# Will this change to a Trainium2 kernel pass its check?

The kernel runs 3 model parts in a row (swinl, vae, smol135) on the 8 cores of one Trainium2 chip. It is written with Tile and Bass and kept as a source tree under src/, which a build step joins into one file. The check builds it, runs it in the instruction-level simulator with the race detector on, and compares the outputs with a reference. The source before the change passes.

## The change

~~~diff
--- a/src/common/stream.py
+++ b/src/common/stream.py
@@ -1,6 +1,9 @@
-RING = 10
+RING = 4
 def rings(m):
     return [[m.tc.alloc_semaphore(f"stream{r}{k}") for k in range(RING)] for r in "ab"]
+def cut(t, view, src, pieces):
+    n = view.shape[1] // pieces
+    return [(t, view[:, n * k : n * k + n], src[:, n * k : n * k + n]) for k in range(pieces)]
 def send(m, ring, loads, first=0, small=(), sem=None):
     q, each = m.nc.sync, -(-len(small) // max(len(loads), 1))
     for n, (_, out, src) in enumerate(loads):
@@ -10,8 +13,9 @@
         q.dma_start(out=out, in_=src).then_inc(ring[i % RING], 16)
         for _, out, src in small[each * n : each * n + each]:
             q.dma_start(out=out, in_=src).then_inc(sem, 16)
-def landed(engine, ring, i):
-    engine.wait_ge(ring[i % RING], 16 * (i // RING + 1))
+def landed(engine, ring, *loads):
+    for i in loads:
+        engine.wait_ge(ring[i % RING], 16 * (i // RING + 1))
 def finished(ring, loads):
     done = {}
     for i, (t, _, _) in enumerate(loads):
--- a/src/smol135/attn.py
+++ b/src/smol135/attn.py
@@ -1,6 +1,7 @@
 from src.common.api import ALU, COPY, EXP, X, XY, ds
+from src.common import stream
 from src.common.order import whole
-from src.smol135 import rms
+from src.smol135 import plan, rms
 from src.smol135.config import BLOCKS, FEATS, HEADS, PAIRS
 COLS = 6
 QK, V_ = ((1, 0, 384), (2, 384, 768)), (3, 768, 960)
@@ -100,12 +101,15 @@
         if t % 6 == 0:
             P.wait_ge(l.act, act + 1 + t // 6)
         if t == BLOCKS:
-            P.wait_ge(l.dve, dve + 1)
+            P.wait_ge(l.dve, dve + 2)
             P.matmul(m.bank[4][:, 32:50], lhsT=m.c.ones32[:], rhs=d.es[:], start=True, stop=True).then_inc(l.pe, 1)
         for j in range(PAIRS):
             lhs = d.vn[:, j, t, :] if t < BLOCKS else d.vnew[:, j % 3, :, :].rearrange("p c i -> p (c i)")
             i = P.matmul(m.bank[3][:, COLS * j : COLS * j + COLS], lhsT=lhs, rhs=d.e[:, t, COLS * j : COLS * j + COLS], start=t + j == 0, stop=t == BLOCKS, skip_group_check=True)
     i.then_inc(l.pe, 1)
+    stream.landed(V, m.rings[1], *plan.WO)
+    V.tensor_copy(d.wo[64:128, :, :], d.wo[0:64, :, :]).then_inc(l.dve, 1)
+    dve += 1
     V.wait_ge(l.act, act + 2)
     V.tensor_reduce(out=d.es[:], in_=d.e[:].rearrange("p t (j c) -> p j t c", c=2), axis=XY, op=ALU.add).then_inc(l.dve, 1)
     V.wait_ge(l.pe, pe + 1)
@@ -132,6 +136,9 @@
     d, l = m.d, m.lanes[2]
     done = {}
     with m.tc.tile_critical(name="decode_attn", done=done):
+        loads = plan.weights(m, 1)
+        m.nc.sync.wait_ge(l.dve, 1)
+        stream.send(m, m.rings[1], loads)
         tokens(m, l)
         as4 = lambda t: t.rearrange("p (r f b) -> p r f b", r=1, b=2)
         rms.run(m, l, 0, d.x[:].unsqueeze(1), "smol135_g_a", as4(d.h[:, 0:10]), pe=0, act=0, dve=2)
@@ -141,8 +148,9 @@
         scores(m, l, pe=6, dve=17)
         softmax(m, l, pe=8, act=3, dve=21)
         mix(m, l, pe=10, act=3, dve=26)
-        out(m, l, pe=12, dve=31)
+        out(m, l, pe=12, dve=32)
+        done |= stream.finished(m.rings[1], loads)
         done[l.act, 5] = whole([d.r, m.c.eps, m.bank[0], d.raw, d.sc, d.e, m.bank[1], m.bank[2]])
-        done[l.dve, 32] = whole([d.every, d.x, d.sq, d.t, d.r, d.h, m.c.vec[1], d.raw, d.swap, d.vnew, d.qa, d.rt, d.qr, d.kr, d.sc, m.c.newmask, d.nx, d.mx, d.m18, d.dg, d.mb, m.c.tab32, d.e, d.es, d.rec, d.rs2, m.c.sel, d.un, d.mix, d.x1, *m.bank])
+        done[l.dve, 33] = whole([d.wo, d.every, d.x, d.sq, d.t, d.r, d.h, m.c.vec[1], d.raw, d.swap, d.vnew, d.qa, d.rt, d.qr, d.kr, d.sc, m.c.newmask, d.nx, d.mx, d.m18, d.dg, d.mb, m.c.tab32, d.e, d.es, d.rec, d.rs2, m.c.sel, d.un, d.mix, d.x1, *m.bank])
         done[l.pe, 13] = whole([m.c.ones, m.c.ones32, d.sq, d.h, d.w3, d.raw, d.swap, m.c.tab16, d.kr, d.qr, d.kt, d.mx, m.c.tab32, d.dg, d.es, d.vn, d.vnew, d.e, d.wo, d.mix, *m.bank])
 
--- a/src/smol135/plan.py
+++ b/src/smol135/plan.py
@@ -1,6 +1,7 @@
-def cache(m, n):
+def cache(m, n, b):
     t, src = (m.d.kn if n == "k" else m.d.vn), m.ins[f"smol135_{n}_past"]
-    return [(t, t[:, 3 * b : 3 * b + 3].rearrange("p h t d -> p h (t d)"), src[b, :, :, :].rearrange("h (p t) d -> p h (t d)", p=128)) for b in range(2)]
+    return [(t, t[:, 3 * b + h].rearrange("p t d -> p (t d)"), src[b, h, :, :].rearrange("(p t) d -> p (t d)", p=128)) for h in range(3)]
+WO = (4,)
 def weights(m, part):
     d, i, out = m.d, m.ins, []
     first = ((d.w3, d.w3[:, :, 0:576], "w_q"), (d.w3, d.w3[:, :, 576:768], "w_k"), (d.w3, d.w3[:, :, 768:960], "w_v"))
--- a/src/swinl/attn.py
+++ b/src/swinl/attn.py
@@ -11,7 +11,7 @@
         P.wait_ge(l.pool, at.pool + p + 1)
         P.wait_ge(l.act, at.act + ACT[f"k{g}"])
         if p % 2 == 0:
-            landed(P, m.rings[0], plan.BIAS0 if g == 0 else plan.BV + g)
+            landed(P, m.rings[0], *plan.BIAS[g])
     if u >= 4:
         P.wait_ge(l.act, at.act + ACT[f"X{u - 4}"])
     ps = unit(m, u)
--- a/src/swinl/back.py
+++ b/src/swinl/back.py
@@ -1,6 +1,5 @@
 from src.common import consts, stream
 from src.common.order import whole
-from src.smol135 import plan as decode_plan
 from src.swinl import ln2, mlp, oproj, out, plan
 from src.vae import plan as vae_plan
 def run(m):
@@ -13,7 +12,7 @@
         oproj.own_half(m, l)
         oproj.run(m, l, pe=1, dve=2)
         m.nc.sync.wait_ge(l.pe, 5)
-        loads = plan.rest(m) + vae_plan.weights(m) + decode_plan.cache(m, "k") + decode_plan.cache(m, "v")
+        loads = plan.rest(m) + vae_plan.weights(m)
         stream.send(m, m.rings[1], loads)
         ln2.run(m, l, pe=1, act=0, dve=2)
         mlp.run(m, l, pe=7, act=7, dve=15)
--- a/src/swinl/front.py
+++ b/src/swinl/front.py
@@ -32,7 +32,7 @@
         ln1.run(m, l, pe=0, act=0, dve=3)
         nc.scalar.preload_act_table_set("natural_log_exp_and_others")
         at = Lanes(pe=7, act=6, dve=20, pool=2)
-        nc.vector.wait_ge(m.rings[0][plan.TABLES], 16)
+        stream.landed(nc.vector, m.rings[0], plan.TABLES)
         nc.vector.tensor_copy(c.tab16[:, 128:256], c.tab32[:, 128:256]).then_inc(l.dve, 1)
         at = at._replace(dve=at.dve + 1)
         steps(m, l, at)
--- a/src/swinl/ln1.py
+++ b/src/swinl/ln1.py
@@ -8,7 +8,7 @@
 def run(m, l, pe, act, dve):
     s, V, S, P = m.s, m.nc.vector, m.nc.scalar, m.nc.tensor
     def stats(t, p):
-        landed(V, m.rings[0], plan.X0 + t)
+        landed(V, m.rings[0], plan.X[t])
         parts = [s.x[:p, t, 384 * c : 384 * c + 384] for c in range(2)]
         norms.token_stats(V, l, parts, s.st[:p, t, :, :], s.mv[:p, t, :], dve + BN[t] - 1)
         S.wait_ge(l.dve, dve + BN[t] + 1)
--- a/src/swinl/mlp.py
+++ b/src/swinl/mlp.py
@@ -17,7 +17,7 @@
 def down(m, l, u):
     s, P = m.s, m.nc.tensor
     if u in (12, 18):
-        landed(P, m.rings[1], plan.DOWN2 if u == 12 else plan.DOWN3)
+        landed(P, m.rings[1], *plan.DOWN[u // 6])
     for f in range(6):
         out = m.bank[6 + f // 3][:, 160 * (f % 3) : 160 * (f % 3) + 160]
         i = P.matmul(out, lhsT=s.wdn[u // 6][:, u % 6, 128 * f : 128 * f + 128], rhs=s.hid[:, u, :], start=u == 0 and f % 3 == 0, stop=u == HIDDEN - 1, skip_group_check=True)
@@ -40,8 +40,8 @@
             P.wait_ge(l.dve, dve + 2 * u - 2)
         if u >= 4:
             P.wait_ge(l.act, act + u - 3)
-        if u == 18:
-            landed(P, m.rings[1], plan.UP3)
+        if u in (12, 18):
+            landed(P, m.rings[1], *plan.UP[u // 6])
         ps = m.bank[UP[u % 4]][:, 0:160]
         for k in range(6):
             i = P.matmul(ps, lhsT=s.wup[u // 6][:, k, 128 * (u % 6) : 128 * (u % 6) + 128], rhs=s.h2t[:, k, :], start=k == 0, stop=k == 5)
--- a/src/swinl/plan.py
+++ b/src/swinl/plan.py
@@ -1,28 +1,31 @@
-from src.common.api import dram, ds
+from src.common.api import AP, dram, ds
+from src.common.stream import cut
 from src.swinl.config import OWN, TILES
-X0, EYE, WQ, WK, TABLES, BIAS0, WV, BV = 0, 3, 4, 5, 6, 7, 8, 9
+X, EYE, WQ, WK, TABLES, BIAS, WV, BV = (0, 1, 2), 3, (4, 5), (6, 7), 8, ((9, 10), (14, 15), (16, 17)), (11, 12), 13
 def front(m):
     s, c, i = m.s, m.c, m.ins
-    bias = lambda g: (s.bias[g], s.bias[g][:], dram(i["swinl_pos_bias"], 896 + 4 * g * 2559, [[1, 128], [2559, 4], [1, 576]]))
+    weight = lambda t, n: cut(t, t[:], rows(i["swinl_" + n]), 2)
+    bias = lambda g: cut(s.bias[g], s.bias[g][:], dram(i["swinl_pos_bias"], 896 + 4 * g * 2559, [[1, 128], [2559, 4], [1, 576]]), 2)
     out = [(s.x, s.x[:p, t, :], i["swinl_x"][128 * t : 128 * t + p, :]) for t, p in TILES]
-    out += [(c.tab32, c.tab32[:, 0:128], m.tables[:, 0:128]), (s.wq, s.wq[:], rows(i["swinl_w_q"])), (s.wk, s.wk[:], rows(i["swinl_w_k"]))]
-    out += [(c.tab32, c.tab32[:, 128:384], m.tables[:, 128:384]), bias(0), (s.wv, s.wv[:], rows(i["swinl_w_v"]))]
-    return out + [(s.bv, s.bv[:], dram(i["swinl_b_v"], 0, [[0, 128], [1, 384]])), bias(1), bias(2)]
+    out += [(c.tab32, c.tab32[:, 0:128], m.tables[:, 0:128])] + weight(s.wq, "w_q") + weight(s.wk, "w_k")
+    out += [(c.tab32, c.tab32[:, 128:384], m.tables[:, 128:384])] + bias(0) + weight(s.wv, "w_v")
+    return out + [(s.bv, s.bv[:], dram(i["swinl_b_v"], 0, [[0, 128], [1, 384]]))] + bias(1) + bias(2)
 def back(m, pid):
     s, i, half = m.s, m.ins, pid % 2
-    out = [(s.xo, s.xo[:80, :, :], i["swinl_x"][ds(half * OWN, OWN), :].rearrange("(s p) d -> p s d", p=80))]
+    out = [(s.wo, s.wo[:, 3 * k : 3 * k + 3, :], rows(i["swinl_w_o"][ds(at * 384, 384), :])) for k, at in enumerate((half, 1 - half))]
+    out += [(s.xo, s.xo[:80, :, :], i["swinl_x"][ds(half * OWN, OWN), :].rearrange("(s p) d -> p s d", p=80))]
     out += [(s.bo, s.bo[0:1, :], i["swinl_b_o"][:].rearrange("(o f) -> o f", o=1))]
     out += [(m.c.edge, m.c.edge[:], m.edges[ds(pid * 128, 128), :]), (m.c.sel, m.c.sel[:], m.halves[:, :]), (m.c.newmask, m.c.newmask[:2, :], m.newmask[:, :])]
-    out = [(s.wo, s.wo[:, 3 * k : 3 * k + 3, :], rows(i["swinl_w_o"][ds(at * 384, 384), :])) for k, at in enumerate((half, 1 - half))] + out
-    return out + [up(m, 0), down(m, 0), up(m, 1), down(m, 1), up(m, 2)]
-DOWN2, UP3, DOWN3 = 0, 1, 2
+    return out + up(m, 0) + down(m, 0) + up(m, 1) + down(m, 1)
+UP, DOWN = {2: (0, 1, 2), 3: (6, 7, 8)}, {2: (3, 4, 5), 3: (9, 10, 11)}
 def rest(m):
-    return [down(m, 2), up(m, 3), down(m, 3)]
+    return up(m, 2) + down(m, 2) + up(m, 3) + down(m, 3)
 def up(m, c):
-    return m.s.wup[c], m.s.wup[c][:], rows(m.ins["swinl_w_up"][:, 768 * c : 768 * c + 768])
+    return cut(m.s.wup[c], m.s.wup[c][:], rows(m.ins["swinl_w_up"][:, 768 * c : 768 * c + 768]), 3)
 def down(m, c):
-    return m.s.wdn[c], m.s.wdn[c][:], rows(m.ins["swinl_w_down"][768 * c : 768 * c + 768, :])
+    return cut(m.s.wdn[c], m.s.wdn[c][:], rows(m.ins["swinl_w_down"][768 * c : 768 * c + 768, :]), 3)
 def rows(view):
+    view = view if isinstance(view, AP) else view[:, :]
     return view.rearrange("(f p) c -> p f c", p=128)
 def pieces():
     spans = [[(c, max(160 * c, 96 * r - 2), min(160 * c + 160, 96 * r + 98, 768)) for c in range(8)] for r in range(8)]
--- a/src/swinl/qkv.py
+++ b/src/swinl/qkv.py
@@ -10,7 +10,7 @@
         before = BANK_BEFORE[name]
         P.wait_ge(*((l.act, at.act + ACT[before]) if before in ACT else (l.dve, at.dve + DVE[before])))
     if name in ("Q0", "K0", "V1"):
-        landed(P, ring, {"Q": plan.WQ, "K": plan.WK, "V": plan.WV}[name[0]])
+        landed(P, ring, *{"Q": plan.WQ, "K": plan.WK, "V": plan.WV}[name[0]])
     bank = m.bank[PROJECT_BANK[name]]
     for f in range(FEATS):
         if name == "Q0":
--- a/src/vae/attn.py
+++ b/src/vae/attn.py
@@ -1,8 +1,9 @@
-from src.common import norms, pipes
+from src.common import norms, pipes, stream
 from src.common.api import ALU, BF16, COPY, EXP, IDENT, X
 from src.common.consts import column
 from src.common.order import whole
 from src.smol135 import keys
+from src.smol135 import plan as decode_plan
 from src.vae.blocks import aggregate
 from src.vae.config import N, SCALE, TILES
 def normed(m):
@@ -55,13 +56,12 @@
                 V.tensor_scalar(out=v.q2[:, o, :], in0=ps, scalar1=SCALE, scalar2=None, op0=ALU.mult).then_inc(l.dve, 1)
         V.wait_ge(l.pe, 9)
         V.tensor_scalar(out=v.row[0:1, :], in0=m.bank[1][0:1, 0:N], scalar1=SCALE, scalar2=None, op0=ALU.mult).then_inc(l.dve, 1)
-        P.wait_ge(l.act, 3)
-        for j, banks in ((0, (2, 3)), (1, (4, 5))):
-            keys.flip(m, l, 4 + j, banks, pe=9 + 2 * j, act=4 + j, dve=6 + j)
-        V.tensor_copy(m.d.wo[64:128, :, :], m.d.wo[0:64, :, :]).then_inc(l.dve, 1)
-        done[l.act, 6] = whole([v.qt, v.q2, m.d.kt, m.c.vec[1], *m.bank])
-        done[l.dve, 9] = whole([m.d.wo, v.row, v.one, v.bk, v.qt, v.q2, m.d.kt, m.c.vec[1], *m.bank])
-        done[l.pe, 13] = whole([v.wq, v.wkt, v.h, v.qt, v.bk, m.d.kn, m.c.tab16, *m.bank])
+        P.wait_ge(l.act, 4)
+        for j, banks in ((0, (2, 3)), (1, (4, 5)), (2, (7, 0))):
+            keys.flip(m, l, 3 + j, banks, pe=9 + 2 * j, act=4 + j, dve=6 + j)
+        done[l.act, 7] = whole([v.qt, v.q2, m.d.kt, m.c.vec[1], *m.bank])
+        done[l.dve, 9] = whole([v.row, v.one, v.bk, v.qt, v.q2, m.d.kt, m.c.vec[1], *m.bank])
+        done[l.pe, 15] = whole([v.wq, v.wkt, v.h, v.qt, v.bk, m.d.kn, m.c.tab16, *m.bank])
 def scores(m, l):
     v, V, S, P = m.v, m.nc.vector, m.nc.scalar, m.nc.tensor
     for c in range(2):
@@ -93,6 +93,9 @@
     v, l, V, S, P = m.v, m.lanes[0], m.nc.vector, m.nc.scalar, m.nc.tensor
     done = {}
     with m.tc.tile_critical(name="vae_attend", done=done):
+        loads = decode_plan.cache(m, "v", 0) + decode_plan.cache(m, "v", 1) + decode_plan.weights(m, 0)
+        m.nc.sync.wait_ge(l.pe, 2)
+        stream.send(m, m.rings[0], loads)
         scores(m, l)
         rows_of_h(m, l, pe=2, act=2, dve=2)
         V.wait_ge(l.act, 2)
@@ -137,6 +140,7 @@
         V.wait_ge(l.dve, 16)
         V.tensor_copy(v.tail[:].rearrange("p (k t) -> p k t", k=4), v.yt[:, :, 80:96]).then_inc(l.dve, 1)
         S.preload_act_table_set("sqrt_and_others")
+        done |= stream.finished(m.rings[0], loads)
         done[l.act, 7] = whole([v.p, v.sm, v.mx, v.hn, v.ph, v.mix, m.c.vec[1], *m.bank])
         done[l.dve, 17] = whole([v.p, v.sm, v.mx, v.hn, v.pt, v.ph, v.mix, v.yt, v.tail, v.xin, m.c.vec[1], *m.bank])
         done[l.pe, 18] = whole([v.row, v.one, v.q2, v.ht, v.p, v.hn, v.pt, v.ph, v.wv, v.mix, v.wo, m.c.tab16, *m.bank])
--- a/src/vae/blocks.py
+++ b/src/vae/blocks.py
@@ -30,7 +30,7 @@
     v, l, V, S, P = m.v, m.lanes[1], m.nc.vector, m.nc.scalar, m.nc.tensor
     done = {}
     with m.tc.tile_critical(name="vae_first", done=done):
-        loads = decode_plan.weights(m, 0)
+        loads = decode_plan.cache(m, "k", 0)
         m.nc.sync.wait_ge(l.dve, 13)
         stream.send(m, m.rings[0], loads)
         fold_keys(m, l)
@@ -55,18 +55,16 @@
             i = V.bn_stats(out=v.st2l[:, 6 * k : 6 * k + 6], in_=m.bank[FIRST[k]][:, 1 : 1 + N])
         i.then_inc(l.dve, 1)
         S.preload_act_table_set("sqrt_and_others")
-        for j, banks in ((0, (5, 6)), (1, (7, 4))):
-            keys.flip(m, l, j, banks, pe=10 + 2 * j, act=4 + j, dve=14 + j)
         done |= stream.finished(m.rings[0], loads)
-        done[l.act, 6] = whole([v.wkt, v.s1, v.sd, v.sc, v.sh, v.xs, m.c.eps, m.d.kt, *m.bank])
+        done[l.act, 4] = whole([v.wkt, v.s1, v.sd, v.sc, v.sh, v.xs, m.c.eps, *m.bank[:5]])
         done[l.dve, 14] = whole([v.st2l])
-        done[l.dve, 16] = whole([v.wkt, v.ct, v.tmp, v.st1, v.mv, v.d, v.sd, v.sc, v.sh, v.s1, m.d.kt, m.c.vec[1], m.c.edge, *m.bank])
-        done[l.pe, 14] = whole([v.wk, v.wc1, v.mv, v.d, v.s1, m.d.kn, m.c.tab16, m.c.tab32, *m.bank])
+        done[l.dve, 14] = done[l.dve, 14] + whole([v.wkt, v.ct, v.tmp, v.st1, v.mv, v.d, v.sd, v.sc, v.sh, v.s1, m.c.vec[1], m.c.edge, *m.bank[:5]])
+        done[l.pe, 10] = whole([v.wk, v.wc1, v.mv, v.d, v.s1, m.c.tab16, m.c.tab32, *m.bank[:5]])
 def second(m):
     v, l, V, S, P = m.v, m.lanes[0], m.nc.vector, m.nc.scalar, m.nc.tensor
     done = {}
     with m.tc.tile_critical(name="vae_second", done=done):
-        loads = decode_plan.weights(m, 1)
+        loads = decode_plan.cache(m, "k", 1)
         m.nc.sync.wait_ge(l.dve, 11)
         stream.send(m, m.rings[1], loads)
         aggregate(m, l, v.st2)
@@ -91,11 +89,11 @@
             stats(k - 1)
         stats(TILES - 1).then_inc(l.dve, 1)
         S.preload_act_table_set("sqrt_and_others")
-        for j, banks in ((0, (0, 1)), (1, (2, 3))):
-            keys.flip(m, l, 2 + j, banks, pe=6 + 2 * j, act=2 + j, dve=16 + j)
+        for j, banks in ((0, (0, 1)), (1, (2, 3)), (2, (5, 6))):
+            keys.flip(m, l, j, banks, pe=6 + 2 * j, act=2 + j, dve=16 + j)
         done |= stream.finished(m.rings[1], loads)
-        done[l.act, 4] = whole([v.s2, v.sd, v.sc, v.sh, m.c.eps, m.d.kt, *m.bank])
+        done[l.act, 5] = whole([v.s2, v.sd, v.sc, v.sh, m.c.eps, m.d.kt, *m.bank])
         done[l.dve, 16] = whole([v.st3l])
-        done[l.dve, 18] = whole([v.ct, v.st2, v.mv, v.d, v.sd, v.sc, v.sh, v.s2, v.xin, v.xs, m.d.kt, m.c.vec[1], m.c.edge, *m.bank])
-        done[l.pe, 10] = whole([v.wc2, v.mv, v.d, v.s2, m.d.kn, m.c.tab16, m.c.tab32, *m.bank])
+        done[l.dve, 19] = whole([v.ct, v.st2, v.mv, v.d, v.sd, v.sc, v.sh, v.s2, v.xin, v.xs, m.d.kt, m.c.vec[1], m.c.edge, *m.bank])
+        done[l.pe, 12] = whole([v.wc2, v.mv, v.d, v.s2, m.d.kn, m.c.tab16, m.c.tab32, *m.bank])
 
--- a/src/vae/plan.py
+++ b/src/vae/plan.py
@@ -1,7 +1,8 @@
+from src.common.stream import cut
 def weights(m):
     v, i = m.v, m.ins
     rows = lambda n: i["vae_w_" + n][:, :].rearrange("(k p) o -> p k o", p=128)
-    conv = lambda t, n: (t, t[:].rearrange("p j k o -> p (j k) o"), i["vae_w_" + n][:, :, :].rearrange("j (k p) o -> p (j k) o", p=128))
-    out = [conv(v.wc1, "c1"), (v.wk, v.wk[:], rows("k")), conv(v.wc2, "c2")]
+    conv = lambda t, n: cut(t, t[:].rearrange("p j k o -> p (j k) o"), i["vae_w_" + n][:, :, :].rearrange("j (k p) o -> p (j k) o", p=128), 4)
+    out = conv(v.wc1, "c1") + [(v.wk, v.wk[:], rows("k"))] + conv(v.wc2, "c2")
     return out + [(t, t[:], rows(n)) for t, n in ((v.wq, "q"), (v.wv, "v"), (v.wo, "o"))]
 
~~~

## Review

The diff moves the decode cache and weight loads between critical blocks and adds flips at banks (7, 0) and (5, 6). From the hunks of src/vae/blocks.py: which banks does vae_second use before its flips, and with which counts do the engines reach them?

~~~text
$ cat -n src/vae/blocks.py | sed -n '1,80p'
1	from src.common import norms, pipes, stream
2	from src.common.api import ALU, COPY, SILU
3	from src.common.consts import column
4	from src.common.order import whole
5	from src.smol135 import keys
6	from src.smol135 import plan as decode_plan
7	from src.vae.config import HALO, N, TILES, WIDE
8	FIRST, SECOND = (0, 1, 2, 3), (5, 6, 7, 4)
9	def aggregate(m, l, every):
10	    for k in range(TILES):
11	        i = m.nc.vector.bn_aggr(out=m.v.mv[:, k, :], in_=every[:, :, 6 * k : 6 * k + 6])
12	    i.then_inc(l.dve, 1)
13	def edges(m, l, t, n, act):
14	    V, w = m.nc.vector, t.shape[2]
15	    V.wait_ge(l.act, act)
16	    for a, side in ((0, 0), (w - n, 1)):
17	        i = V.tensor_scalar(out=t[:, :, a : a + n], in0=t[:, :, a : a + n], scalar1=m.c.edge[:, side : side + 1], scalar2=None, op0=ALU.mult)
18	    i.then_inc(l.dve, 1)
19	def fold_keys(m, l):
20	    v, V, S = m.v, m.nc.vector, m.nc.scalar
21	    for e in range(4):
22	        ps = pipes.flips(m, l, e, [v.wk[:, c, 128 * e : 128 * e + 128] for c in range(4)])
23	        if e % 2 == 0:
24	            V.wait_ge(l.pe, e + 1)
25	            V.tensor_copy(v.wkt[:, e, :], ps).then_inc(l.dve, 1)
26	        else:
27	            S.wait_ge(l.pe, e + 1)
28	            S.activation(out=v.wkt[:, e, :], in_=ps, func=COPY).then_inc(l.act, 1)
29	def first(m):
30	    v, l, V, S, P = m.v, m.lanes[1], m.nc.vector, m.nc.scalar, m.nc.tensor
31	    done = {}
32	    with m.tc.tile_critical(name="vae_first", done=done):
33	        loads = decode_plan.weights(m, 0)
34	        m.nc.sync.wait_ge(l.dve, 13)
35	        stream.send(m, m.rings[0], loads)
36	        fold_keys(m, l)
37	        V.tensor_tensor(out=v.ct[:], in0=column(m, "vae_b_c1c", n=4), in1=column(m, "vae_time", n=4), op=ALU.add)
38	        V.tensor_copy(v.tmp[:, :, 0:48].rearrange("p k (r s) -> p k r s", r=4), v.st1[:, 0:4, :].rearrange("p r (k s) -> p k r s", k=4))
39	        V.tensor_copy(v.tmp[:, :, 48:54], v.st1[:, 4, :].rearrange("p (k s) -> p k s", k=4)[:, :, 0:6]).then_inc(l.dve, 1)
40	        V.wait_ge(l.dve, 3)
41	        for k in range(TILES):
42	            i = V.bn_aggr(out=v.mv[:, k, :], in_=v.tmp[:, k, :])
43	        i.then_inc(l.dve, 1)
44	        norms.group_scale(m, l, 4, v.mv, "vae_g_r1", "vae_b_r1", None, pe=4, act=2, dve=4)
45	        S.preload_act_table_set("silu_and_others")
46	        S.wait_ge(l.dve, 12)
47	        for k in range(TILES):
48	            i = S.activation(out=v.s1[:, k, :], in_=v.xs[:, :, k], func=SILU, scale=v.sc[:, k : k + 1], bias=v.sh[:, k : k + 1])
49	        i.then_inc(l.act, 1)
50	        edges(m, l, v.s1, 2, act=4)
51	        P.wait_ge(l.dve, 13)
52	        pipes.conv(m, l, FIRST, v.wc1, v.s1, WIDE - 2)
53	        for k in range(TILES):
54	            V.wait_ge(l.pe, 7 + k)
55	            i = V.bn_stats(out=v.st2l[:, 6 * k : 6 * k + 6], in_=m.bank[FIRST[k]][:, 1 : 1 + N])
56	        i.then_inc(l.dve, 1)
57	        S.preload_act_table_set("sqrt_and_others")
58	        for j, banks in ((0, (5, 6)), (1, (7, 4))):
59	            keys.flip(m, l, j, banks, pe=10 + 2 * j, act=4 + j, dve=14 + j)
60	        done |= stream.finished(m.rings[0], loads)
61	        done[l.act, 6] = whole([v.wkt, v.s1, v.sd, v.sc, v.sh, v.xs, m.c.eps, m.d.kt, *m.bank])
62	        done[l.dve, 14] = whole([v.st2l])
63	        done[l.dve, 16] = whole([v.wkt, v.ct, v.tmp, v.st1, v.mv, v.d, v.sd, v.sc, v.sh, v.s1, m.d.kt, m.c.vec[1], m.c.edge, *m.bank])
64	        done[l.pe, 14] = whole([v.wk, v.wc1, v.mv, v.d, v.s1, m.d.kn, m.c.tab16, m.c.tab32, *m.bank])
65	def second(m):
66	    v, l, V, S, P = m.v, m.lanes[0], m.nc.vector, m.nc.scalar, m.nc.tensor
67	    done = {}
68	    with m.tc.tile_critical(name="vae_second", done=done):
69	        loads = decode_plan.weights(m, 1)
70	        m.nc.sync.wait_ge(l.dve, 11)
71	        stream.send(m, m.rings[1], loads)
72	        aggregate(m, l, v.st2)
73	        norms.group_scale(m, l, 4, v.mv, "vae_g_r2", "vae_b_r2", v.ct[:], pe=0, act=0, dve=1)
74	        S.preload_act_table_set("silu_and_others")
75	        S.wait_ge(l.dve, 10)
76	        for k in range(TILES):
77	            i = S.activation(out=v.s2[:, k, :], in_=m.bank[FIRST[k]][:, 0 : WIDE - 2], func=SILU, scale=v.sc[:, k : k + 1], bias=v.sh[:, k : k + 1])
78	        i.then_inc(l.act, 1)
79	        edges(m, l, v.s2, 1, act=2)
80	        P.wait_ge(l.dve, 11)
~~~

Lines 1-80 gave SECOND as (5, 6, 7, 4), and vae_second reads banks 0 to 3 in its SILU; they did not show the convolution or statistics before the flips. From the hunk at line 91: which banks does that section read last, and what counts precede the flips?

~~~text
$ cat -n src/vae/blocks.py | sed -n '80,102p'
80	        P.wait_ge(l.dve, 11)
81	        pipes.conv(m, l, SECOND, v.wc2, v.s2, N)
82	        def residual(k):
83	            V.wait_ge(l.pe, 3 + k)
84	            V.scalar_tensor_tensor(out=v.xin[:, k, :], in0=m.bank[SECOND[k]][:, 0:N], scalar=column(m, "vae_b_c2c", k), in1=v.xs[:, HALO : HALO + N, k], op0=ALU.add, op1=ALU.add).then_inc(l.dve, 1)
85	        def stats(k):
86	            V.wait_ge(l.dve, 12 + k)
87	            return V.bn_stats(out=v.st3l[:, 6 * k : 6 * k + 6], in_=v.xin[:, k, :])
88	        residual(0)
89	        for k in range(1, TILES):
90	            residual(k)
91	            stats(k - 1)
92	        stats(TILES - 1).then_inc(l.dve, 1)
93	        S.preload_act_table_set("sqrt_and_others")
94	        for j, banks in ((0, (0, 1)), (1, (2, 3))):
95	            keys.flip(m, l, 2 + j, banks, pe=6 + 2 * j, act=2 + j, dve=16 + j)
96	        done |= stream.finished(m.rings[1], loads)
97	        done[l.act, 4] = whole([v.s2, v.sd, v.sc, v.sh, m.c.eps, m.d.kt, *m.bank])
98	        done[l.dve, 16] = whole([v.st3l])
99	        done[l.dve, 18] = whole([v.ct, v.st2, v.mv, v.d, v.sd, v.sc, v.sh, v.s2, v.xin, v.xs, m.d.kt, m.c.vec[1], m.c.edge, *m.bank])
100	        done[l.pe, 10] = whole([v.wc2, v.mv, v.d, v.s2, m.d.kn, m.c.tab16, m.c.tab32, *m.bank])
~~~

The flips in the hunks of src/vae/blocks.py and src/vae/attn.py pass banks and counts to keys.flip, imported from src/smol135. Which engine waits on what inside keys.flip, and which columns of d.kn and d.kt does index j choose?

~~~text
$ cat -n src/smol135/keys.py | sed -n '1,30p'
1	from src.common import pipes
2	from src.common.api import COPY
3	def flip(m, l, j, banks, pe, act, dve):
4	    d, V, S = m.d, m.nc.vector, m.nc.scalar
5	    for a, b, bank in ((0, 8, banks[0]), (8, 11, banks[1])):
6	        ps = pipes.flips(m, l, bank, [d.kn[:, j, t, :] for t in range(a, b)])
7	        out = d.kt[:, j, a:b, :].rearrange("p t k -> p (t k)")
8	        if a == 0:
9	            V.wait_ge(l.pe, pe + 1)
10	            V.tensor_copy(out, ps).then_inc(l.dve, 1)
11	        else:
12	            S.wait_ge(l.pe, pe + 2)
13	            S.activation(out=out, in_=ps, func=COPY).then_inc(l.act, 1)
~~~

Second writes its residual from banks 5, 6, 7, 4 (line 84), and keys.flip lines 5-13 show no wait by the tensor engine before pipes.flips fills a bank. Hazard one: the new flip on (5, 6) may overwrite unread residual input. Where are pipes.flips and pipes.conv defined?

~~~text
$ grep -rnE 'def (flips|conv|flip|group_scale|column|whole|block|critical|tile_critical)\b' src
src/swinl/attn.py:34:def flip(m, l, p, at, j):
src/common/order.py:5:def whole(tensors):
src/common/consts.py:70:def column(m, name, f=0, n=1):
src/common/pipes.py:7:def conv(m, l, banks, w, src, n):
src/common/pipes.py:13:def flips(m, l, bank, blocks):
src/common/norms.py:11:def group_scale(m, l, bank, mv, gain, bias, add, pe, act, dve):
src/smol135/keys.py:3:def flip(m, l, j, banks, pe, act, dve):
~~~

The grep placed conv and flips in src/common/pipes.py at lines 7 and 13, and group_scale in src/common/norms.py at line 11. Does either function in src/common/pipes.py hold the tensor engine until the vector engine has read a bank, and how often does each increment l.pe?

~~~text
$ cat -n src/common/pipes.py | sed -n '1,30p'
1	from src.common.api import BF16
2	def dense(m, l, banks, w, src, n):
3	    for o in range(4):
4	        for k in range(4):
5	            i = m.nc.tensor.matmul(m.bank[banks[o]][:, 0:n], lhsT=w[:, k, 128 * o : 128 * o + 128], rhs=src[:, k, :], start=k == 0, stop=k == 3)
6	        i.then_inc(l.pe, 1)
7	def conv(m, l, banks, w, src, n):
8	    for o in range(4):
9	        for j in range(3):
10	            for k in range(4):
11	                i = m.nc.tensor.matmul(m.bank[banks[o]][:, 0:n], lhsT=w[:, j, k, 128 * o : 128 * o + 128], rhs=src[:, k, j : j + n], start=j + k == 0, stop=j + k == 5)
12	        i.then_inc(l.pe, 1)
13	def flips(m, l, bank, blocks):
14	    ps = m.bank[bank][:].bitcast(BF16)
15	    for n, block in enumerate(blocks):
16	        i = m.nc.tensor.transpose(out=ps[:, 128 * n : 128 * n + 128], in_=block, identity=m.c.eye)
17	    i.then_inc(l.pe, 1)
18	    return ps[:, 0 : 128 * len(blocks)]
~~~

The diff also replaces the wait and adds a flip on banks (7, 0) in src/vae/attn.py, after a read of bank 1 by the vector engine. Which banks do the projections fill, who drains them, and which act and dve counts stand before the flips?

~~~text
$ cat -n src/vae/attn.py | sed -n '9,66p'
9	    v, l, V, S = m.v, m.lanes[1], m.nc.vector, m.nc.scalar
10	    done = {}
11	    with m.tc.tile_critical(name="vae_normed", done=done):
12	        aggregate(m, l, v.st3)
13	        norms.group_scale(m, l, 0, v.mv, "vae_g_at", "vae_b_at", None, pe=0, act=0, dve=1)
14	        S.preload_act_table_set("exp_and_others")
15	        V.wait_ge(l.dve, 9)
16	        S.wait_ge(l.dve, 9)
17	        for k in range(TILES):
18	            sc, sh = v.sc[:, k : k + 1], v.sh[:, k : k + 1]
19	            if k < 2:
20	                V.tensor_scalar(out=v.h[:, k, :], in0=v.xin[:, k, :], scalar1=sc, scalar2=sh, op0=ALU.mult, op1=ALU.add).then_inc(l.dve, 1)
21	            else:
22	                S.activation(out=v.h[:, k, :], in_=v.xin[:, k, :], func=IDENT, scale=sc, bias=sh).then_inc(l.act, 1)
23	        done[l.act, 3] = whole([v.h, v.xin, v.sd, v.sc, v.sh, m.c.eps])
24	        done[l.dve, 11] = whole([v.h, v.xin, v.st3, v.mv, v.d, v.sd, v.sc, v.sh, m.c.vec[1], m.bank[0]])
25	        done[l.pe, 2] = whole([v.mv, v.d, m.c.tab32, m.bank[0]])
26	def queries(m):
27	    v, l, V, S, P = m.v, m.lanes[2], m.nc.vector, m.nc.scalar, m.nc.tensor
28	    done = {}
29	    with m.tc.tile_critical(name="vae_queries", done=done):
30	        V.memset(v.row[:], 0.0)
31	        V.memset(v.one[:], 1.0)
32	        V.tensor_copy(v.bk[:], column(m, "vae_b_k", n=4)).then_inc(l.dve, 1)
33	        pipes.dense(m, l, (1, 2, 3, 4), v.wq, v.h, N)
34	        for o in range(TILES):
35	            ps, b = m.bank[1 + o][:, 0:N], column(m, "vae_b_q", o)
36	            if o % 2 == 0:
37	                S.wait_ge(l.pe, o + 1)
38	                S.activation(out=v.qt[:, o, :], in_=ps, func=IDENT, bias=b).then_inc(l.act, 1)
39	            else:
40	                V.wait_ge(l.pe, o + 1)
41	                V.tensor_scalar(out=v.qt[:, o, :], in0=ps, scalar1=b, scalar2=None, op0=ALU.add).then_inc(l.dve, 1)
42	        P.wait_ge(l.act, 2)
43	        P.wait_ge(l.dve, 3)
44	        pipes.dense(m, l, (5, 6, 7, 0), v.wkt, v.qt, N)
45	        for e in range(TILES):
46	            i = P.matmul(m.bank[1][0:1, 0:N], lhsT=v.bk[:, e : e + 1], rhs=v.qt[:, e, :], start=e == 0, stop=e == TILES - 1)
47	        i.then_inc(l.pe, 1)
48	        for o in range(TILES):
49	            ps = m.bank[(5, 6, 7, 0)[o]][:, 0:N]
50	            if o % 2 == 0:
51	                S.wait_ge(l.pe, 5 + o)
52	                S.activation(out=v.q2[:, o, :], in_=ps, func=COPY, scale=SCALE).then_inc(l.act, 1)
53	            else:
54	                V.wait_ge(l.pe, 5 + o)
55	                V.tensor_scalar(out=v.q2[:, o, :], in0=ps, scalar1=SCALE, scalar2=None, op0=ALU.mult).then_inc(l.dve, 1)
56	        V.wait_ge(l.pe, 9)
57	        V.tensor_scalar(out=v.row[0:1, :], in0=m.bank[1][0:1, 0:N], scalar1=SCALE, scalar2=None, op0=ALU.mult).then_inc(l.dve, 1)
58	        P.wait_ge(l.act, 3)
59	        for j, banks in ((0, (2, 3)), (1, (4, 5))):
60	            keys.flip(m, l, 4 + j, banks, pe=9 + 2 * j, act=4 + j, dve=6 + j)
61	        V.tensor_copy(m.d.wo[64:128, :, :], m.d.wo[0:64, :, :]).then_inc(l.dve, 1)
62	        done[l.act, 6] = whole([v.qt, v.q2, m.d.kt, m.c.vec[1], *m.bank])
63	        done[l.dve, 9] = whole([m.d.wo, v.row, v.one, v.bk, v.qt, v.q2, m.d.kt, m.c.vec[1], *m.bank])
64	        done[l.pe, 13] = whole([v.wq, v.wkt, v.h, v.qt, v.bk, m.d.kn, m.c.tab16, *m.bank])
65	def scores(m, l):
66	    v, V, S, P = m.v, m.nc.vector, m.nc.scalar, m.nc.tensor
~~~

pipes.flips lines 13-18 hold no wait, and the tensor engine's last wait is dve 11, so second's flip on (5, 6) has none for residual; in queries, bank 0 is drained by line 55 while the changed wait covers the act count. Hazard two is RING = 4. What does stream.send wait for before reusing a ring semaphore?

~~~text
$ cat -n src/common/stream.py | sed -n '1,30p'
1	RING = 10
2	def rings(m):
3	    return [[m.tc.alloc_semaphore(f"stream{r}{k}") for k in range(RING)] for r in "ab"]
4	def send(m, ring, loads, first=0, small=(), sem=None):
5	    q, each = m.nc.sync, -(-len(small) // max(len(loads), 1))
6	    for n, (_, out, src) in enumerate(loads):
7	        i = first + n
8	        if i >= RING:
9	            q.wait_ge(ring[i % RING], 16 * (i // RING))
10	        q.dma_start(out=out, in_=src).then_inc(ring[i % RING], 16)
11	        for _, out, src in small[each * n : each * n + each]:
12	            q.dma_start(out=out, in_=src).then_inc(sem, 16)
13	def landed(engine, ring, i):
14	    engine.wait_ge(ring[i % RING], 16 * (i // RING + 1))
15	def finished(ring, loads):
16	    done = {}
17	    for i, (t, _, _) in enumerate(loads):
18	        done.setdefault((ring[i % RING], 16 * (i // RING + 1)), []).append(t[:])
19	    return done
~~~

Hazard three is the count plan.WO = (4,) and the moved decode loads, which the diff takes from src/smol135/plan.py. Which load has index 4 in weights part 1, and which tiles do parts 0 and 1 write?

~~~text
$ cat -n src/smol135/plan.py | sed -n '1,40p'
1	def cache(m, n):
2	    t, src = (m.d.kn if n == "k" else m.d.vn), m.ins[f"smol135_{n}_past"]
3	    return [(t, t[:, 3 * b : 3 * b + 3].rearrange("p h t d -> p h (t d)"), src[b, :, :, :].rearrange("h (p t) d -> p h (t d)", p=128)) for b in range(2)]
4	def weights(m, part):
5	    d, i, out = m.d, m.ins, []
6	    first = ((d.w3, d.w3[:, :, 0:576], "w_q"), (d.w3, d.w3[:, :, 576:768], "w_k"), (d.w3, d.w3[:, :, 768:960], "w_v"))
7	    for t, view, n in (first, ((d.wg, d.wg[:], "w_gate"), (d.wu, d.wu[:], "w_up")))[part]:
8	        src = i["smol135_" + n]
9	        out += [(t, view[:, 0:4, :], src[0:512, :].rearrange("(k p) o -> p k o", p=128)), (t, view[0:64, 4, :], src[512:576, :])]
10	    if part:
11	        out += [(d.wo, d.wo[0:64, :, :], i["smol135_w_o"][:, :].rearrange("(h d) o -> d h o", d=64))]
12	        out += [(d.wd, d.wd[:96, :, :], i["smol135_w_down"][:, :].rearrange("(j p) o -> p j o", p=96))]
13	    return out
~~~

From the hunks, the tiles of the decode branch are filled later, and bank tiles appear in many done lists. Hazard four is placement: where are the tiles m.d and m.bank created?

~~~text
$ grep -rnE '\b(kn|vn|wo|w3|bank|wup|kt|wgu|w_gate)\b *[=,:(]|"(kn|vn|wo|w3|kt|bank|wup|wdn)|alloc|place\(|tile\(' src
src/swinl/front.py:37:        at = at._replace(dve=at.dve + 1)
src/swinl/front.py:47:        done[l.act, act] = whole([c.vec[0], c.eps, s.mv, s.rs, s.ht, s.kt, s.p, s.mx, s.pt, s.ln, s.rec, *m.bank])
src/swinl/front.py:48:        done[l.pe, pe] = whole([c.tab16, c.ones, s.h, s.ht, s.wq, s.wk, s.wv, *s.bias, s.qz, s.kt, s.v, s.p, s.pt, c.rows[0], *m.bank])
src/swinl/attn.py:66:            for bank, lhs in ((6, s.v[:, k, 32 * h : 32 * h + 32]), (7, m.c.ones[:, 0:32])):
src/swinl/plan.py:16:    out = [(s.wo, s.wo[:, 3 * k : 3 * k + 3, :], rows(i["swinl_w_o"][ds(at * 384, 384), :])) for k, at in enumerate((half, 1 - half))] + out
src/swinl/back.py:26:        done[l.pe, 33] = whole([m.c.rows[1], m.c.tab16, m.c.ones, s.xo, s.bo, s.mixo, *s.mixr, s.wo, s.h2, s.h2t, *s.wup, *s.wdn, s.hid, s.x1, *m.bank])
src/swinl/qkv.py:14:    bank = m.bank[PROJECT_BANK[name]]
src/swinl/qkv.py:27:    bank = m.bank[PROJECT_BANK[name.upper()]]
src/vae/attn.py:62:        done[l.act, 6] = whole([v.qt, v.q2, m.d.kt, m.c.vec[1], *m.bank])
src/vae/attn.py:63:        done[l.dve, 9] = whole([m.d.wo, v.row, v.one, v.bk, v.qt, v.q2, m.d.kt, m.c.vec[1], *m.bank])
src/vae/attn.py:64:        done[l.pe, 13] = whole([v.wq, v.wkt, v.h, v.qt, v.bk, m.d.kn, m.c.tab16, *m.bank])
src/vae/attn.py:133:        pipes.dense(m, l, (0, 1, 2, 7), v.wo, v.mix, N)
src/vae/attn.py:142:        done[l.pe, 18] = whole([v.row, v.one, v.q2, v.ht, v.p, v.hn, v.pt, v.ph, v.wv, v.mix, v.wo, m.c.tab16, *m.bank])
src/vae/plan.py:6:    return out + [(t, t[:], rows(n)) for t, n in ((v.wq, "q"), (v.wv, "v"), (v.wo, "o"))]
src/vae/blocks.py:61:        done[l.act, 6] = whole([v.wkt, v.s1, v.sd, v.sc, v.sh, v.xs, m.c.eps, m.d.kt, *m.bank])
src/vae/blocks.py:63:        done[l.dve, 16] = whole([v.wkt, v.ct, v.tmp, v.st1, v.mv, v.d, v.sd, v.sc, v.sh, v.s1, m.d.kt, m.c.vec[1], m.c.edge, *m.bank])
src/vae/blocks.py:64:        done[l.pe, 14] = whole([v.wk, v.wc1, v.mv, v.d, v.s1, m.d.kn, m.c.tab16, m.c.tab32, *m.bank])
src/vae/blocks.py:97:        done[l.act, 4] = whole([v.s2, v.sd, v.sc, v.sh, m.c.eps, m.d.kt, *m.bank])
src/vae/blocks.py:99:        done[l.dve, 18] = whole([v.ct, v.st2, v.mv, v.d, v.sd, v.sc, v.sh, v.s2, v.xin, v.xs, m.d.kt, m.c.vec[1], m.c.edge, *m.bank])
src/vae/blocks.py:100:        done[l.pe, 10] = whole([v.wc2, v.mv, v.d, v.s2, m.d.kn, m.c.tab16, m.c.tab32, *m.bank])
src/schedule.py:22:        consts.place(m)
src/common/arena.py:56:            t = nc.alloc_sbuf_tensor_at(e[0], [128, *e[2:]], e[1], offset=base + at)
src/common/arena.py:65:    m.bank = [nc.alloc_psum_tensor(f"bank{b}", [128, 512], F32) for b in range(8)]
src/common/arena.py:68:    s.wup, s.wdn = ([getattr(s, f"w{n}{c}") for c in range(4)] for n in ("up", "dn"))
src/common/stream.py:3:    return [[m.tc.alloc_semaphore(f"stream{r}{k}") for k in range(RING)] for r in "ab"]
src/common/order.py:4:    return Lanes(*(m.tc.alloc_semaphore(f"{name}_{e}") for e in Lanes._fields))
src/common/consts.py:12:def place(m):
src/common/consts.py:35:    m.vecsem, m.latesem = m.tc.alloc_semaphore("vectors"), m.tc.alloc_semaphore("late_vectors")
src/common/pipes.py:13:def flips(m, l, bank, blocks):
src/common/norms.py:11:def group_scale(m, l, bank, mv, gain, bias, add, pe, act, dve):
src/smol135/attn.py:16:    for bank, a, b in (*QK, V_):
src/smol135/attn.py:20:    for n, (bank, a, b) in enumerate(QK):
src/smol135/attn.py:23:    for n, (bank, a, b) in enumerate(QK):
src/smol135/attn.py:147:        done[l.pe, 13] = whole([m.c.ones, m.c.ones32, d.sq, d.h, d.w3, d.raw, d.swap, m.c.tab16, d.kr, d.qr, d.kt, d.mx, m.c.tab32, d.dg, d.es, d.vn, d.vnew, d.e, d.wo, d.mix, *m.bank])
src/smol135/rms.py:4:def run(m, l, bank, x, gain, out, pe, act, dve):
src/smol135/plan.py:6:    first = ((d.w3, d.w3[:, :, 0:576], "w_q"), (d.w3, d.w3[:, :, 576:768], "w_k"), (d.w3, d.w3[:, :, 768:960], "w_v"))
src/smol135/plan.py:11:        out += [(d.wo, d.wo[0:64, :, :], i["smol135_w_o"][:, :].rearrange("(h d) o -> d h o", d=64))]
src/smol135/prep.py:6:    tails = (d.w3, d.wg, d.wu)
src/smol135/keys.py:6:        ps = pipes.flips(m, l, bank, [d.kn[:, j, t, :] for t in range(a, b)])
src/build.py:20:    return SRC.parent / (module.replace(".", "/") + ".py")
(45 lines in all)
~~~

The lines showed sync waiting for the previous use of a ring semaphore from load 4 on, load 4 of part 1 being d.wo, and no offsets. The grep placed tile allocation at src/common/arena.py:56. Which offsets do the decode tiles have, and whom do they overlap?

~~~text
$ cat -n src/common/arena.py | sed -n '1,75p'
1	from types import SimpleNamespace
2	from src.common.api import BF16, F32, U8
3	SBUF_BYTES = 207 * 1024
4	B, F = BF16, F32
5	CONST = [
6	    ("c_tab32", F, 384), ("c_tab16", B, 256), ("c_ones", B, 128), ("c_ones32", F, 128), ("c_eps", F, 2),
7	    ("c_rows0", B, 128), ("c_vec0", F, 18), ("c_rows1", B, 128), ("c_vec1", F, 106), ("c_edge", F, 2), ("c_sel", F, 8), ("c_newmask", F, 36),
8	    ("v_xs", B, 100, 4), ("v_st1", F, 8, 48),
9	]
10	ATT = [
11	    ("s_x", B, 3, 768), ("s_h", B, 3, 768), ("s_ht", B, 6, 320), ("s_wq", B, 6, 384), ("s_wk", B, 6, 384), ("s_wv", B, 6, 384),
12	    ("s_bias0", B, 4, 576), ("s_bias1", B, 4, 576), ("s_bias2", B, 4, 576), ("s_bv", B, 384),
13	    ("s_qt", B, 3, 320), ("s_qz", B, 3, 4, 320), ("s_kt", B, 3, 320), ("s_v", B, 3, 384), ("s_p", B, 15, 384), ("s_mx", F, 32),
14	    ("s_pt", B, 4, 2, 1024), ("s_ln", F, 320), ("s_rec", F, 2, 320), ("s_st", F, 3, 2, 6), ("s_mv", F, 3, 2), ("s_rs", F, 6),
15	]
16	ATT_NEXT = [
17	    ("v_wc1", B, 3, 4, 512), ("v_wk", B, 4, 512), ("v_wkt", B, 4, 512), ("v_wc2", B, 3, 4, 512), ("v_wq", B, 4, 512), ("v_wv", B, 4, 512), ("v_wo", B, 4, 512),
18	    ("d_kn", B, 6, 11, 128), ("d_vn", B, 6, 11, 128),
19	]
20	BACK = [
21	    ("s_mix0", B, 2, 160), ("s_mix1", B, 2, 160), ("s_mix2", B, 2, 160), ("s_mixr0", B, 160), ("s_mixr1", B, 160), ("s_mixr2", B, 160),
22	    ("s_xl", B, 160, 4), ("s_xr", B, 160, 2), ("s_st1", F, 4, 2, 6), ("s_yo", B, 2, 768),
23	    ("s_st2", F, 2, 2, 6), ("s_mv2", F, 2, 2), ("s_rs2", F, 4), ("s_nb2", F, 2),
24	]
25	BACK_LOW = [
26	    ("s_mixo", B, 3, 160), ("s_wo", B, 6, 768), ("s_xo", B, 2, 768), ("s_bo", B, 768), ("s_h2", B, 2, 768), ("s_h2t", B, 6, 160), ("s_x1", B, 2, 2, 768), ("s_hid", B, 24, 160),
27	]
28	BACK_NEXT = [
29	    ("d_raw", B, 896), ("d_swap", B, 896), ("d_vnew", B, 3, 2, 64), ("d_sc", F, 12, 36), ("d_e", B, 12, 36), ("d_qa", F, 3, 18), ("d_qr", B, 2, 9, 2), ("d_kr", B, 3, 2),
30	    ("d_nx", F, 18), ("d_mx", F, 18), ("d_m18", F, 1), ("d_dg", F, 18), ("d_mb", F, 18), ("d_es", F, 18), ("d_rec", F, 18), ("d_rs2", F, 18, 2), ("d_un", F, 18, 2), ("d_mix", B, 2, 9),
31	    ("d_x", F, 5, 2), ("d_sq", B, 80), ("d_r", F, 32), ("d_t", F, 80), ("d_h", B, 80), ("d_every", B, 8, 64), ("d_x1", F, 5, 2), ("d_x1all", F, 8, 10),
32	    ("d_hid", B, 32), ("d_gs", F, 32), ("d_part", F, 80), ("d_parts", F, 8, 80), ("d_tot", F, 80), ("d_y2", B, 80), ("d_yo", B, 640), ("d_rt", F, 2, 2, 2),
33	]
34	MLPW = [(f"s_w{n}{c}", B, 6, 768) for c in range(4) for n in ("up", "dn")]
35	MLPW_NEXT = [
36	    ("d_kt", B, 6, 11, 128), ("d_wo", B, 9, 576), ("d_w3", B, 5, 960), ("d_wg", B, 5, 192), ("d_wu", B, 5, 192), ("d_wd", B, 2, 576),
37	    ("v_tmp", F, 4, 54), ("v_mv", F, 4, 2), ("v_d", F, 4), ("v_sd", F, 4), ("v_sc", F, 4), ("v_sh", F, 4), ("v_ct", F, 4), ("v_xin", F, 4, 96), ("v_s1", B, 4, 100), ("v_s2", B, 4, 98),
38	    ("v_st2l", F, 24), ("v_st2", F, 8, 24), ("v_st3l", F, 24), ("v_st3", F, 8, 24), ("v_h", B, 4, 96), ("v_ht", B, 4, 768), ("v_qt", B, 4, 96), ("v_q2", B, 4, 96),
39	    ("v_row", B, 96), ("v_bk", B, 4), ("v_hn", B, 6, 512), ("v_p", B, 768), ("v_mx", F, 4), ("v_sm", F, 4), ("v_one", B, 384), ("v_pt", B, 6, 96), ("v_ph", B, 4, 96),
40	    ("v_mix", B, 4, 96), ("v_yt", B, 4, 96), ("v_tail", B, 64), ("v_yo", B, 512),
41	]
42	STRETCHES = ((CONST,), (ATT, ATT_NEXT), (BACK + BACK_LOW,), (MLPW, MLPW_NEXT))
43	def size(entry):
44	    n = 4 if entry[1] == F32 else 2
45	    for d in entry[2:]:
46	        n *= d
47	    return -(-n // 32) * 32
48	def draw(m, stack):
49	    nc = m.nc
50	    stack.enter_context(nc.sbuf_tensor("arena", [128, SBUF_BYTES], U8))
51	    base = nc.sbuf_base - SBUF_BYTES
52	    for owner in "csvd":
53	        setattr(m, owner, SimpleNamespace())
54	    def lay(entries, at):
55	        for e in entries:
56	            t = nc.alloc_sbuf_tensor_at(e[0], [128, *e[2:]], e[1], offset=base + at)
57	            setattr(getattr(m, e[0][0]), e[0][2:], t)
58	            at += size(e)
59	        return at
60	    top = 0
61	    for uses in STRETCHES:
62	        low = top + sum(map(size, BACK)) if uses[0][0] is BACK[0] else None
63	        top = max([lay(u, top) for u in uses] + ([lay(BACK_NEXT, low)] if low else []))
64	        assert top <= SBUF_BYTES, (uses[0][0][0], top)
65	    m.bank = [nc.alloc_psum_tensor(f"bank{b}", [128, 512], F32) for b in range(8)]
66	    s = m.s
67	    s.bias, s.mix, s.mixr = ([getattr(s, f"{n}{g}") for g in range(3)] for n in ("bias", "mix", "mixr"))
68	    s.wup, s.wdn = ([getattr(s, f"w{n}{c}") for c in range(4)] for n in ("up", "dn"))
~~~

The unordered bank accesses matter by the rule the simulator applies. The race detector is named in none of the source files read so far, so the documentation is searched: does it judge by happens-before order or by simulated time, and does it cover PSUM?

~~~text
$ grep -rnE '[Rr]ace.?(detect|condition|check)|vector.?clock|happens.before' docs
(library or docs, not printed)
~~~

The hunk in vae_attend puts value-cache and w3 loads on rings[0] behind l.pe 2 there. Which instruction gives pe 2 in scores, and does anything there wait for the vector engine?

~~~text
$ cat -n src/vae/attn.py | sed -n '65,120p'
65	def scores(m, l):
66	    v, V, S, P = m.v, m.nc.vector, m.nc.scalar, m.nc.tensor
67	    for c in range(2):
68	        ps = m.bank[1 + c][:N, 0:384]
69	        P.matmul(ps, lhsT=v.row[:], rhs=v.one[:], start=True, stop=False)
70	        for k in range(TILES):
71	            i = P.matmul(ps, lhsT=v.q2[:, k, :], rhs=v.ht[:, k, 384 * c : 384 * c + 384], start=False, stop=k == TILES - 1)
72	        i.then_inc(l.pe, 1)
73	        V.wait_ge(l.pe, c + 1)
74	        i = V.tensor_reduce(out=v.mx[:N, c : c + 1], in_=ps, axis=X, op=ALU.max, negate=True)
75	    i.then_inc(l.dve, 1)
76	    V.wait_ge(l.dve, 1)
77	    V.tensor_tensor(out=v.mx[:N, 2:3], in0=v.mx[:N, 0:1], in1=v.mx[:N, 1:2], op=ALU.min).then_inc(l.dve, 1)
78	    S.wait_ge(l.dve, 2)
79	    for c in range(2):
80	        S.activation(out=v.p[:N, 384 * c : 384 * c + 384], in_=m.bank[1 + c][:N, 0:384], func=EXP, bias=v.mx[:N, 2:3], accum_out=v.sm[:N, c : c + 1]).then_inc(l.act, 1)
81	def rows_of_h(m, l, pe, act, dve):
82	    v, V, S = m.v, m.nc.vector, m.nc.scalar
83	    for n in range(3):
84	        ps = pipes.flips(m, l, 3 + n, [v.ht[:, k, 128 * t : 128 * t + 128] for t in (2 * n, 2 * n + 1) for k in range(4)])
85	        out = v.hn[:, 2 * n : 2 * n + 2, :].rearrange("p t c -> p (t c)")
86	        if n < 2:
87	            V.wait_ge(l.pe, pe + n + 1)
88	            V.tensor_copy(out, ps).then_inc(l.dve, 1)
89	        else:
90	            S.wait_ge(l.pe, pe + n + 1)
91	            S.activation(out=out, in_=ps, func=COPY).then_inc(l.act, 1)
92	def attend(m):
93	    v, l, V, S, P = m.v, m.lanes[0], m.nc.vector, m.nc.scalar, m.nc.tensor
94	    done = {}
95	    with m.tc.tile_critical(name="vae_attend", done=done):
96	        scores(m, l)
97	        rows_of_h(m, l, pe=2, act=2, dve=2)
98	        V.wait_ge(l.act, 2)
99	        V.tensor_tensor(out=v.sm[:N, 2:3], in0=v.sm[:N, 0:1], in1=v.sm[:N, 1:2], op=ALU.add).then_inc(l.dve, 1)
100	        V.wait_ge(l.dve, 5)
101	        V.reciprocal(v.sm[:N, 3:4], v.sm[:N, 2:3]).then_inc(l.dve, 1)
102	        V.wait_ge(l.dve, 6)
103	        V.tensor_scalar(out=v.p[:N, :], in0=v.p[:N, :], scalar1=v.sm[:N, 3:4], scalar2=None, op0=ALU.mult).then_inc(l.dve, 1)
104	        P.wait_ge(l.dve, 7)
105	        ps = m.bank[6][:, 0:288].bitcast(BF16)
106	        for t in range(6):
107	            i = P.transpose(out=ps[:, 96 * t : 96 * t + 96], in_=v.p[:N, 128 * t : 128 * t + 128], identity=m.c.eye[:N, :N])
108	        i.then_inc(l.pe, 1)
109	        V.wait_ge(l.pe, 6)
110	        V.tensor_copy(v.pt[:].rearrange("p t q -> p (t q)"), ps).then_inc(l.dve, 1)
111	        P.wait_ge(l.dve, 8)
112	        P.wait_ge(l.act, 3)
113	        for c in range(TILES):
114	            for t in range(6):
115	                i = P.matmul(m.bank[(0, 1, 2, 7)[c]][:, 0:N], lhsT=v.hn[:, t, 128 * c : 128 * c + 128], rhs=v.pt[:, t, :], start=t == 0, stop=t == 5)
116	            i.then_inc(l.pe, 1)
117	        for c in range(TILES):
118	            q, out, ps = (V, S)[c % 2], v.ph[:, c, :], m.bank[(0, 1, 2, 7)[c]][:, 0:N]
119	            q.wait_ge(l.pe, 7 + c)
120	            (V.tensor_copy(out, ps) if c % 2 == 0 else S.activation(out=out, in_=ps, func=COPY)).then_inc((l.dve, l.act)[c % 2], 1)
~~~

The documentation pointed to its PSUM page: unordered accesses by two engines to one bank and quadrant are reported, whatever their bytes. src/vae/attn.py 65-120 gave pe 2 as the second score matmul, after queries. src/common/arena.py 34-42 and 60-63 overlay d_wo and d_w3 on the MLP weights; the other occupants' release, and d.wo's use in smol135/attn.py, stay open.

## Verdict

1. The change moves decode loads, sets RING = 4 and flips three key heads in vae_second and three in vae_queries.
2. src/smol135/keys.py:5-13 and src/common/pipes.py:13-18 never make the tensor engine wait before filling a bank.
3. Before, vae_second flipped into banks 0 to 3. The activation at blocks.py:77 drained these, and edges with P.wait_ge(l.dve, 11) ordered it. The new flip uses (5, 6). SECOND puts the convolution there, and the vector engine reads them at line 84 (dve 12 and 13). The tensor engine's last wait is dve 11, so writing and reading are unordered: this should fire.
4. In vae_queries the new flip uses (7, 0). Bank 7 is drained by the activation at attn.py:52 with act 4, which the new wait covers. Bank 0 is drained by the vector engine at line 55, with dve 5 (1 + 2 + 2). The tensor engine waited for dve 3: this should fire too.
5. The PSUM page says that the detector reports such a pair by bank and quadrant.
6. stream.send (lines 8-9) waits for the previous use of a semaphore, and the diff's landed waits for 16 more, the count of the load itself. Load 4 of part 1 is d.wo.
7. Open: placement of other tiles until their release, and the decode block's queue and counts. No line read shows a cycle. Items 3 and 4 weigh most, so a data race is likely.

Forecast: data race.

## The check

~~~text
tile_stack_swinl_vae_smol135.py: 32 modules, 1408 lines
E   concourse.bass_interp.WorkerRaceCondition: Worker process crashed during simulation: 1 (exit code 1), 2 (exit code 1), 3 (exit code 1), 4 (exit code 1), 5 (exit code 1), 6 (exit code 1), 7 (exit code 1), 8 (exit code 1)
E   Worker 1 raised bass_rust.PsumBankConflict: PSUM bank conflict (core 0): PE WRITE(bank5) and the earlier DVE READ(bank5) both use PSUM bank 5, partitions 0-31, and nothing orders them: the earlier instruction is DVE instruction #159 and engine PE is only synchronized with DVE instructions through #158. Two engines may not access one 2048-byte PSUM bank within the same 32-partition quadrant at the same time, reads included and whether or not their bytes overlap (here partitions 0-127 on DVE and 0-127 on PE): the bank is one single-ported RAM per partition and the hardware does not arbitrate. On trn2 the NEFF runs to completion and NRT reports TRAINIUM_NC_ERROR_TYPE_PSUM_COLLISION (NRT_EXEC_COMPLETED_WITH_ERR, code 1004), a colliding read can return corrupted data and a colliding Activation or DVE write is mostly dropped; measured for every pairing of a PE write, an Activation read or write and a DVE read or write in one block, clean across quadrants and across banks. Order the two with a semaphore wait, or put them on different banks. (neuron-cc's scheduler fences such pairs, in a
E   Prior Instruction I-2697 : DVE TensorScalarPtr wait:S[a_pe]>=66 out=[dt.float32@timed_kernel/v_xin_216_set:[[384, 128], [1, 96]]] in=[dt.float32@bank5_set:[[512, 128], [1, 96]], dt.float32@timed_kernel/c_vec1_102_set+66:[[106, 128], [1, 1]], dt.bfloat16@timed_kernel/v_xs_106_set+8:[[400, 128], [4, 96]]] op0=AluOpType.add reverse0=False op1=AluOpType.add reverse1=False apply_transpose=False is_tensor_scalar_addr=False is_scalar_tensor_tensor=True is_tensor_tensor_scan=False negate_second_output=False  update:S[a_dve]++1 layer=timed_kernel
E   Current Instruction I-2743 :  PE Matmult out=[dt.bfloat16@bank5_set:[[1024, 128], [1, 128]]] in=[dt.bfloat16@timed_kernel/c_tab16_95_set:[[256, 128], [1, 128]], dt.bfloat16@timed_kernel/d_kn_137_set+2816:[[8448, 128], [1, 128]]] start_tensor_calc=True stop_tensor_calc=True is_transpose=True tile_size=(128, 128) tile_position=(0, 0)  layer=timed_kernel
E   Prior READ AP: PhysicalAccessPattern(ap=[[512, 128], [1, 96]], offset=0, dtype=dt.float32, dynamic_ap_info=None, memref='bank5', memsetref='bank5_set', shape_register=None, bass_ap=None)
E   Current WRITE AP: PhysicalAccessPattern(ap=[[1024, 128], [1, 128]], offset=0, dtype=dt.bfloat16, dynamic_ap_info=None, memref='bank5', memsetref='bank5_set', shape_register=None, bass_ap=None)
E   Prior Instruction Traceback:
E     File "test_sim_stack_swinl_vae_smol135.py", line 1161, in test_tile_stack_swinl_vae_smol135
E       _rtest()
E     File "test_sim_stack_swinl_vae_smol135.py", line 867, in test_tile_stack_swinl_vae_smol135
E       _ret = tile_stack_swinl_vae_smol135_kernel(tc, ins, outs)
E     File "src/main.py:22, in tile_stack_swinl_vae_smol135_kernel
E       schedule__run(tc, ins, outs)
E     File "src/schedule.py:34, in schedule__run
E       vae_blocks__second(m)
E     File "src/vae/blocks.py:86, in vae_blocks__second
E       residual(0)
E     File "src/vae/blocks.py:82, in residual
E       V.scalar_tensor_tensor(out=v.xin[:, k, :], in0=m.bank[vae_blocks__SECOND[k]][:, 0:vae_config__N], scalar=common_consts__column(m, "vae_b_c2c", k), in1=v.xs[:, vae_config__HALO : vae_config__HALO + vae_config__N, k], op0=common_api__ALU.add, op1=common_api__ALU.add).then_inc(l.dve, 1)
E   Current Instruction Traceback:
E     File "test_sim_stack_swinl_vae_smol135.py", line 1161, in test_tile_stack_swinl_vae_smol135
E       _rtest()
E     File "test_sim_stack_swinl_vae_smol135.py", line 867, in test_tile_stack_swinl_vae_smol135
E       _ret = tile_stack_swinl_vae_smol135_kernel(tc, ins, outs)
E     File "src/main.py:22, in tile_stack_swinl_vae_smol135_kernel
E       schedule__run(tc, ins, outs)
E     File "src/schedule.py:34, in schedule__run
E       vae_blocks__second(m)
E     File "src/vae/blocks.py:93, in vae_blocks__second
E       smol135_keys__flip(m, l, j, banks, pe=6 + 2 * j, act=2 + j, dve=16 + j)
E     File "src/smol135/keys.py:6, in smol135_keys__flip
E       ps = common_pipes__flips(m, l, bank, [d.kn[:, j, t, :] for t in range(a, b)])
E     File "src/common/pipes.py:16, in common_pipes__flips
E       i = m.nc.tensor.transpose(out=ps[:, 128 * n : 128 * n + 128], in_=block, identity=m.c.eye)
E   (The other workers' errors are in this exception's `raised`, and on stderr.)
1 failed
~~~

## Finding the cause

The run names bank 5: nothing orders the read by residual(0) and the write by the third flip of vae_second, as traced. The decode block's counts stayed open. Which lines of the changed src/smol135/attn.py read d.wo, and what does the tensor engine wait for before each, including in out?

~~~text
$ cat -n src/smol135/attn.py | sed -n '92,156p'
92	    new = d.sc[:, 11:12, :].rearrange("p t (j c) -> p t j c", c=2)
93	    V.tensor_tensor(out=new, in0=new, in1=spread(1), op=ALU.subtract).then_inc(l.dve, 1)
94	    for h in range(2):
95	        S.wait_ge(l.dve, dve + 4 + h)
96	        S.activation(out=d.e[:, 6 * h : 6 * h + 6, :], in_=d.sc[:, 6 * h : 6 * h + 6, :], func=EXP).then_inc(l.act, 1)
97	    S.preload_act_table_set("sqrt_and_others")
98	def mix(m, l, pe, act, dve):
99	    d, V, P = m.d, m.nc.vector, m.nc.tensor
100	    for t in range(BLOCKS + 1):
101	        if t % 6 == 0:
102	            P.wait_ge(l.act, act + 1 + t // 6)
103	        if t == BLOCKS:
104	            P.wait_ge(l.dve, dve + 2)
105	            P.matmul(m.bank[4][:, 32:50], lhsT=m.c.ones32[:], rhs=d.es[:], start=True, stop=True).then_inc(l.pe, 1)
106	        for j in range(PAIRS):
107	            lhs = d.vn[:, j, t, :] if t < BLOCKS else d.vnew[:, j % 3, :, :].rearrange("p c i -> p (c i)")
108	            i = P.matmul(m.bank[3][:, COLS * j : COLS * j + COLS], lhsT=lhs, rhs=d.e[:, t, COLS * j : COLS * j + COLS], start=t + j == 0, stop=t == BLOCKS, skip_group_check=True)
109	    i.then_inc(l.pe, 1)
110	    stream.landed(V, m.rings[1], *plan.WO)
111	    V.tensor_copy(d.wo[64:128, :, :], d.wo[0:64, :, :]).then_inc(l.dve, 1)
112	    dve += 1
113	    V.wait_ge(l.act, act + 2)
114	    V.tensor_reduce(out=d.es[:], in_=d.e[:].rearrange("p t (j c) -> p j t c", c=2), axis=XY, op=ALU.add).then_inc(l.dve, 1)
115	    V.wait_ge(l.pe, pe + 1)
116	    V.reciprocal(d.rec[:], m.bank[4][:, 32:50]).then_inc(l.dve, 1)
117	    V.wait_ge(l.dve, dve + 2)
118	    V.tensor_tensor(out=d.rs2[:], in0=d.rec[:].unsqueeze(2).broadcast_to([128, 18, 2]), in1=m.c.sel[:, 0:2].unsqueeze(1).broadcast_to([128, 18, 2]), op=ALU.mult).then_inc(l.dve, 1)
119	    V.wait_ge(l.pe, pe + 2)
120	    V.wait_ge(l.dve, dve + 3)
121	    V.tensor_tensor(out=d.un[:], in0=m.bank[3][:, 0:36].rearrange("p (j c) -> p j c", c=2), in1=d.rs2[:], op=ALU.mult).then_inc(l.dve, 1)
122	    V.wait_ge(l.dve, dve + 4)
123	    V.tensor_tensor(out=d.mix[:].rearrange("p b h -> p (b h)"), in0=d.un[:, :, 0], in1=d.un[:, :, 1], op=ALU.add).then_inc(l.dve, 1)
124	def out(m, l, pe, dve):
125	    d, V, P = m.d, m.nc.vector, m.nc.tensor
126	    P.wait_ge(l.dve, dve)
127	    for f in range(FEATS):
128	        n = 128 if f < 4 else 64
129	        for h in range(HEADS):
130	            i = P.matmul(m.bank[5][:n, 2 * f : 2 * f + 2], lhsT=d.wo[:, h, 128 * f : 128 * f + n], rhs=d.mix[:, :, h], start=h == 0, stop=h == HEADS - 1)
131	    i.then_inc(l.pe, 1)
132	    V.wait_ge(l.pe, pe + 1)
133	    V.tensor_tensor(out=d.x1[:, 0:4, :].rearrange("p f b -> p (f b)"), in0=m.bank[5][:, 0:8], in1=d.x[:, 0:4, :].rearrange("p f b -> p (f b)"), op=ALU.add)
134	    V.tensor_tensor(out=d.x1[:64, 4, :], in0=m.bank[5][:64, 8:10], in1=d.x[:64, 4, :], op=ALU.add).then_inc(l.dve, 1)
135	def run(m):
136	    d, l = m.d, m.lanes[2]
137	    done = {}
138	    with m.tc.tile_critical(name="decode_attn", done=done):
139	        loads = plan.weights(m, 1)
140	        m.nc.sync.wait_ge(l.dve, 1)
141	        stream.send(m, m.rings[1], loads)
142	        tokens(m, l)
143	        as4 = lambda t: t.rearrange("p (r f b) -> p r f b", r=1, b=2)
144	        rms.run(m, l, 0, d.x[:].unsqueeze(1), "smol135_g_a", as4(d.h[:, 0:10]), pe=0, act=0, dve=2)
145	        m.nc.scalar.preload_act_table_set("exp_and_others")
146	        project(m, l, pe=1, act=1, dve=6)
147	        rope(m, l, pe=4, act=3, dve=11)
148	        scores(m, l, pe=6, dve=17)
149	        softmax(m, l, pe=8, act=3, dve=21)
150	        mix(m, l, pe=10, act=3, dve=26)
151	        out(m, l, pe=12, dve=32)
152	        done |= stream.finished(m.rings[1], loads)
153	        done[l.act, 5] = whole([d.r, m.c.eps, m.bank[0], d.raw, d.sc, d.e, m.bank[1], m.bank[2]])
154	        done[l.dve, 33] = whole([d.wo, d.every, d.x, d.sq, d.t, d.r, d.h, m.c.vec[1], d.raw, d.swap, d.vnew, d.qa, d.rt, d.qr, d.kr, d.sc, m.c.newmask, d.nx, d.mx, d.m18, d.dg, d.mb, m.c.tab32, d.e, d.es, d.rec, d.rs2, m.c.sel, d.un, d.mix, d.x1, *m.bank])
155	        done[l.pe, 13] = whole([m.c.ones, m.c.ones32, d.sq, d.h, d.w3, d.raw, d.swap, m.c.tab16, d.kr, d.qr, d.kt, d.mx, m.c.tab32, d.dg, d.es, d.vn, d.vnew, d.e, d.wo, d.mix, *m.bank])
~~~

In these lines mix copies d.wo after the ring wait (110-111), and out waits for dve 32 before reading it (126-130). The lost order is thus in the flips of blocks.py and attn.py. Does a wait of the tensor engine before each third flip remove the bank conflict?

The message names a tensor-engine write to bank 5 against the read of bank 5 by residual(0) in vae_second, unordered. The change added (2, (5, 6)) to the flip loop of src/vae/blocks.py. SECOND puts convolution outputs 0 and 1 in banks 5 and 6, and residual reads them with dve 12 and 13 (edges gave 11). The tensor engine last waited for dve 11, and keys.flip and pipes.flips wait for nothing before writing. The same gap lies in vae_queries: the added (2, (7, 0)) writes bank 0, which the vector engine reads into v.q2 for o = 3 with dve 5 (1 for v.bk, 2 for v.qt, 2 for v.q2), while the tensor engine had waited for dve 3 and the changed wait covers act 4, hence bank 7. Waits for dve 13 and dve 5 close both gaps; each count comes from instructions that need earlier tensor work.

~~~diff
--- a/src/vae/attn.py
+++ b/src/vae/attn.py
@@ -58,6 +58,8 @@
         V.tensor_scalar(out=v.row[0:1, :], in0=m.bank[1][0:1, 0:N], scalar1=SCALE, scalar2=None, op0=ALU.mult).then_inc(l.dve, 1)
         P.wait_ge(l.act, 4)
         for j, banks in ((0, (2, 3)), (1, (4, 5)), (2, (7, 0))):
+            if j == 2:
+                P.wait_ge(l.dve, 5)
             keys.flip(m, l, 3 + j, banks, pe=9 + 2 * j, act=4 + j, dve=6 + j)
         done[l.act, 7] = whole([v.qt, v.q2, m.d.kt, m.c.vec[1], *m.bank])
         done[l.dve, 9] = whole([v.row, v.one, v.bk, v.qt, v.q2, m.d.kt, m.c.vec[1], *m.bank])
--- a/src/vae/blocks.py
+++ b/src/vae/blocks.py
@@ -90,6 +90,8 @@
         stats(TILES - 1).then_inc(l.dve, 1)
         S.preload_act_table_set("sqrt_and_others")
         for j, banks in ((0, (0, 1)), (1, (2, 3)), (2, (5, 6))):
+            if j == 2:
+                P.wait_ge(l.dve, 13)
             keys.flip(m, l, j, banks, pe=6 + 2 * j, act=2 + j, dve=16 + j)
         done |= stream.finished(m.rings[1], loads)
         done[l.act, 5] = whole([v.s2, v.sd, v.sc, v.sh, m.c.eps, m.d.kt, *m.bank])
~~~

The conflicts on banks 5, 6 and 0 should be gone, and the check likely passes. The waits add no cycle, since dve 13 and dve 5 depend on tensor work ahead of them. The ring counts elsewhere were not all read, so a second fault remains possible.

~~~text
tile_stack_swinl_vae_smol135.py: 32 modules, 1412 lines
Relative error of output 0 in the simulator: 3.998e-03
Relative error of output 1 in the simulator: 4.599e-03
Relative error of output 2 in the simulator: 5.481e-03
1 passed
~~~

The fix was run again with one part left out at a time (lines of the changed kernel):
- src/vae/attn.py:61: needed; without it: E   concourse.bass_interp.WorkerRaceCondition: Worker process crashed during simulation: 1 (exit code 1), 2 (exit code 1), 3 (exit code 1), 4 (exit code 1), 5 (exit code 1), 6 (exit code 1), 7 (exit c
- src/vae/blocks.py:93: needed; without it: E   concourse.bass_interp.WorkerRaceCondition: Worker process crashed during simulation: 1 (exit code 1), 2 (exit code 1), 3 (exit code 1), 4 (exit code 1), 5 (exit code 1), 6 (exit code 1), 7 (exit c

## Why

In src/vae/blocks.py the change adds a third flip in vae_second on banks (5, 6). SECOND places the first two convolution outputs there, and residual reads them on the vector engine, counting dve 12 and 13, while the tensor engine had waited only for dve 11. The run reports PsumBankConflict: nothing orders the flip's write of bank 5 and the earlier read by residual(0). In src/vae/attn.py the added flip on (7, 0) likewise lacks order with the vector engine's read of bank 0, which counts dve 5. With waits for dve 13 and dve 5 the check passed; leaving out either brought back a WorkerRaceCondition, though the cut messages name no bank. In these runs, the check failed while a third flip lacked a wait covering the vector engine's earlier reads of its banks, and passed with both waits.

Read before the verdict: src/vae/blocks.py:1-80, src/vae/blocks.py:80-102, src/smol135/keys.py:1-30, src/common/pipes.py:1-30, src/vae/attn.py:9-66, src/common/stream.py:1-30, src/smol135/plan.py:1-40, src/common/arena.py:1-75, src/vae/attn.py:65-120.
